# Will this change to a Trainium2 kernel pass its check?

The kernel runs 3 model parts in a row (pythia, gemma, granited) on the 8 cores of one Trainium2 chip. It is written with Tile and Bass and kept as a source tree under src/, which a build step joins into one file. The check builds it, runs it in the instruction-level simulator with the race detector on, and compares the outputs with a reference. The source before the change passes.

## The change

~~~diff
--- a/src/common/columns.py
+++ b/src/common/columns.py
@@ -3,37 +3,31 @@
 from src.common.order import run_script
 from src.common.sums import add_on_dve, add_on_pe
 class Columns:
-    def __init__(self, layer, window, plan, got, residual, output, late, stored_by_all):
-        self.L, self.window, self.plan, self.got, self.residual = layer, window, plan, got, residual
-        self.output, self.stored_by_all = output, stored_by_all
-        widths = [c for regions in plan for region in regions for c in region]
-        self.late = len(widths) - late
+    def __init__(self, layer, window, plan, got, residual, output, late, by_all):
+        self.L, self.window, self.got, self.residual, self.output = layer, window, got, residual, output
+        widths = [c for _, _, split in plan for c in split]
         self.pitch = 2 * CORES * max(widths)
         self.rooms = [max(widths[n::2]) for n in range(2)]
-        self.count, self.last = 0, []
+        self.chunks = []
+        for n, (i, f0, split) in enumerate(plan):
+            region = Region(self, i, f0, sum(split) * CORES, n >= len(plan) - by_all)
+            for k, c in enumerate(split):
+                count = len(self.chunks)
+                self.chunks.append(Chunk(region, count, sum(split[:k]), c, count >= len(widths) - late))
     @staticmethod
     def arrivals(plan):
-        return sum(1 + len(region) for regions in plan for region in regions)
-    def run_tile(self, i, script, matmuls, others):
-        chunks, f0 = [], 0
-        for split in self.plan[i]:
-            region = Region(self, i, f0, sum(split) * CORES)
-            for k, c in enumerate(split):
-                chunks.append(Chunk(region, self.count, sum(split[:k]), c, self.count >= self.late))
-                self.count += 1
-            f0 += region.width
-        of = lambda k: chunks[k : k + 1] if k >= 0 else self.last
+        return sum(1 + len(split) for _, _, split in plan)
+    def run(self, script, matmuls, others):
         run_script(script, {
-            "m": lambda k: [matmuls(chunk) for chunk in of(k)],
-            "s": lambda k: [chunk.scatter() for chunk in of(k)],
-            "r": lambda k: [chunk.reduce() for chunk in of(k)],
-            "g": lambda k: [chunk.region.gather() for chunk in of(k)],
+            "m": lambda k: matmuls(self.chunks[k]),
+            "s": lambda k: self.chunks[k].scatter(),
+            "r": lambda k: self.chunks[k].reduce(),
+            "g": lambda k: self.chunks[k].region.gather(),
             **others,
         })
-        self.last = chunks[-1:]
 class Region:
-    def __init__(self, columns, i, f0, width):
-        self.columns, self.i, self.f0, self.width = columns, i, f0, width
+    def __init__(self, columns, i, f0, width, by_all):
+        self.columns, self.i, self.f0, self.width, self.by_all = columns, i, f0, width, by_all
         self.c, self.slot = width // CORES, f0 // CORES
         self.got, self.every = columns.got[:, i, f0 : f0 + width], columns.output.tile[:, i, f0 : f0 + width]
         self.mine = None
@@ -41,19 +35,19 @@
         columns, c = self.columns, self.c
         columns.window.gather(self.every.rearrange("p (r c) -> p r c", c=c), self.mine[:, 0:c], GATHER)
         where = slice(self.i * P, (self.i + 1) * P), slice(self.f0, self.f0 + self.width)
-        by_all = self.i == len(columns.plan) - 1 and self.f0 >= columns.stored_by_all
-        columns.window.behind_arrival(columns.output.store(where, self.every, by_all))
+        columns.window.behind_arrival(columns.output.store(where, self.every, self.by_all))
 class Chunk:
     def __init__(self, region, n, at, c, late):
         self.region, self.n, self.at, self.c, self.late = region, n, at, c, late
         self.width = c * CORES
         self.got = region.got[:, at * CORES : at * CORES + self.width].rearrange("p (r c) -> p r c", c=c)
-    def of_weight(self, w, f, width):
+    def of_weight(self, w, first, f, width):
         r = self.region
+        f0 = r.f0 - first
         if self.c == r.c:
-            return w[:, r.f0 + f : r.f0 + f + width]
+            return w[:, f0 + f : f0 + f + width]
         ranks = slice(f // self.c, (f + width) // self.c)
-        return w[:, r.f0 : r.f0 + r.width].rearrange("p (r c) -> p r c", c=r.c)[:, ranks, self.at : self.at + self.c]
+        return w[:, f0 : f0 + r.width].rearrange("p (r c) -> p r c", c=r.c)[:, ranks, self.at : self.at + self.c]
     def place_part(self):
         columns = self.region.columns
         self.part = columns.L.place("part", [P, self.width], BF16, self.n % 3 * columns.pitch)
--- a/src/gemma/plan.py
+++ b/src/gemma/plan.py
@@ -15,7 +15,7 @@
     "tables": area(166.25, 3.25, "p_out", "g_late"),
     "x_rows": area(169.5, 2.25, "p_out", "g_late"),
     "sums": area(171.75, 2.75, "p_out", "r2e"),
-    "w_gu0": area(0, 27, "g_attn", "r0c"),
+    "w_gu0": area(0, 27, "p_outb", "r0c"),
     "recv_o": area(27, 18, "g_attn", "g_mid"),
     "part_o": area(45, 9, "g_attn", "g_mid"),
     "xT": area(57.5, 13.5, "g_attn", "g_k"),
--- a/src/gemma/stage_attention.py
+++ b/src/gemma/stage_attention.py
@@ -66,6 +66,5 @@
     L.qT = L.place("qT", [P, 2, NCH, TC], BF16)
     L.kT = L.place("kT", [P, 2, NCH, TC], BF16)
     L.kv_mine = L.place("kv_mine", [P, NCH, 2, TC], BF16)
-    L.loads.until("gate_up00")
     run_script(STEPS, {**TABLE, **others, "open_end": open_first}, L, nc=L.nc)
 
--- a/src/pythia/loads.py
+++ b/src/pythia/loads.py
@@ -2,6 +2,7 @@
 from src.common.stream import Load
 from src.common.weights import Weight, by_partition
 from src.pythia.config import D, FC, HW, K, KT, MIX_TILES, MT, NT, Q, V
+from src.pythia.plan import SPLIT
 HALVES = ((0, KT // 2), (KT // 2, KT))
 UP_CUTS = tuple((k, k + 4) for k in range(0, KT, 4))
 DOWN_CUTS = tuple((m, m + 2) for m in range(0, MT, 2))
@@ -39,9 +40,14 @@
         L.w_up.load(by_partition(L.ins["w_up"])),
     ]
 def late_loads(L):
-    w_o = L.tile("w_o", [P, 3, D], BF16, "w_o")
-    L.w_down = Weight(L, "w_down", D, DOWN_CUTS)
-    down = L.w_down.load(by_partition(L.ins["w_down"]))
-    moves = [(w_o[0 : r1 - r0, n, :], L.ins["w_o"][r0:r1, :]) for n, (r0, r1) in enumerate(MIX_TILES)]
-    return [Load("late", [w_o, *down.tiles], moves + down.moves)]
+    L.w_down, L.w_o = [], []
+    for half in range(2):
+        cols = slice(half * SPLIT, (half + 1) * SPLIT)
+        w_o = L.tile(f"w_o{half}", [P, 3, SPLIT], BF16, f"w_o{half}")
+        w_down = Weight(L, f"w_down{half}", SPLIT, DOWN_CUTS)
+        L.w_o.append(w_o)
+        L.w_down.append(w_down)
+        down = w_down.load(by_partition(L.ins["w_down"])[:, :, cols])
+        moves = [(w_o[0 : r1 - r0, n, :], L.ins["w_o"][r0:r1, cols]) for n, (r0, r1) in enumerate(MIX_TILES)]
+        yield Load(f"late{half}", [w_o, *down.tiles], moves + down.moves)
 
--- a/src/pythia/plan.py
+++ b/src/pythia/plan.py
@@ -15,17 +15,19 @@
     "prob": area(165, 8, "p_attn", "p_up"),
     "pt": area(173, 4, "p_attn", "p_up"),
     "qkt": area(177, 8, "p_norm", "p_up"),
-    "mixt": area(185, 3, "p_attn", "p_out"),
+    "mixt": area(185, 3, "p_attn", "p_outb"),
     "mix": area(188, 1.25, "p_attn", "p_up"),
     "tables": area(189.25, 3.75, "p_norm", "p_up"),
-    "small": area(193, 13.75, "p_norm", "p_out"),
-    "w_down": area(0, 50, "p_up", "p_out"),
-    "w_o": area(127.5, 15, "p_up", "p_out"),
-    "hid": area(142.5, 10, "p_up", "p_out"),
-    "xbs": area(50, 5, "p_out"),
-    "xs": area(55, 2.5, "p_out"),
-    "got": area(57.5, 20, "p_out"),
-    "part": area(174.5, 10.5, "p_out"),
+    "small": area(193, 13.75, "p_norm", "p_outb"),
+    "w_down0": area(0, 25, "p_up", "p_out"),
+    "w_o0": area(25, 7.5, "p_up", "p_out"),
+    "w_down1": area(32.5, 25, "p_up", "p_outb"),
+    "w_o1": area(127.5, 7.5, "p_up", "p_outb"),
+    "hid": area(142.5, 10, "p_up", "p_outb"),
+    "xbs": area(135, 5, "p_out", "p_outb"),
+    "xs": area(140, 2.5, "p_out", "p_outb"),
+    "got": area(57.5, 20, "p_out", "p_outb"),
+    "part": area(174.5, 7.5, "p_out", "p_outb"),
     "warming": banks(7, 1, "p_norm"),
     "vectors": banks(0, 1, "p_norm"),
     "angles": banks(4, 1, "p_norm"),
@@ -36,9 +38,11 @@
     "scores": banks(0, 8, "p_attn", "p_up"),
     "mixed": banks(0, 3, "p_attn", "p_up"),
     "up": banks(0, 2, "p_up"),
-    "summed": banks(0, 8, "p_out"),
+    "summed": banks(0, 8, "p_out", "p_outb"),
 }
 SCORES, MIXED = (0, 1, 4, 4), (0, 0, 2, 2)
-CHUNKS = (((224,), (96,)),) * (NT - 1) + (((96,), (112, 64), (32, 16)),)
-WINDOWS = {"out_window": Spec({"got": ("got", [P, NT, D])}, Columns.arrivals(CHUNKS))}
+SPLIT = D // 2
+REGIONS = [(i, 0, (160,)) for i in range(NT)] + [(i, SPLIT, (160,)) for i in range(NT - 1)]
+REGIONS += [(NT - 1, SPLIT, (96,)), (NT - 1, SPLIT + 768, (48, 16))]
+WINDOWS = {"out_window": Spec({"got": ("got", [P, NT, D])}, Columns.arrivals(REGIONS))}
 
--- a/src/pythia/stage_attention.py
+++ b/src/pythia/stage_attention.py
@@ -26,7 +26,7 @@
     run_script(BESIDE_QKV, {**TABLE, "n": mlp_norm}, L, bulk=qkv_woven(L))
 def run_up(L):
     L.copy = L.nc.vector.tensor_copy
-    L.stream.follow("pythia", late_loads(L)).until("late")
+    L.stream.follow("pythia", late_loads(L)).until("late1")
     alloc_hid(L)
     run_script(BESIDE_UP, TABLE, L, bulk=up_woven(L))
     up_alone(L)
--- a/src/pythia/stage_out.py
+++ b/src/pythia/stage_out.py
@@ -4,10 +4,10 @@
 from src.common.names import ALU, BF16, CORES, F32, P
 from src.common.pe import accumulate
 from src.pythia.config import D, HW, MIX_TILES, NT
-from src.pythia.plan import CHUNKS
-SCRIPT = "m0 s0 r-1 g-1 m1 s1 r0 g0"
-LAST_SCRIPT = (
-    "m0 s0 r-1 g-1 m1 s1 r0 g0 m2 s2 r1 m3 s3 m4 s4 tx00 tx01 xe00 xe01 r2 g2 tx02 xe02 k0 r3 v0 r4 g4 qa0"
+from src.pythia.plan import REGIONS, SPLIT
+SCRIPT = (
+    "m0 s0 gain m1 s1 r0 g0 m2 s2 r1 g1 m3 half s3 r2 g2 m4 s4 r3 g3 m5 s5 r4 g4 m6 s6 r5 g5 m7 s7 r6 g6 m8 s8 m9 s9 "
+    "tx00 tx01 xe00 xe01 r7 g7 tx02 xe02 k0 r8 v0 r9 g9 qa0"
 )
 def load_residual(L):
     nc, ins = L.nc, L.ins
@@ -18,35 +18,33 @@
     xbs = L.tile("xbs", [P, NT, HW], F32, "xbs")
     bias = L.small("bias_s", [P, HW], F32)
     for tiles in (slice(0, NT - 1), slice(NT - 1, NT)):
-        at = f0 = 0
-        for c in map(sum, CHUNKS[tiles][0]):
+        for _, f0, split in [region for region in REGIONS if region[0] == tiles.start]:
+            c, at = sum(split), f0 // CORES
             cols = bass.ds(pid * c + f0, c)
             L.stream.load(nc.sync, xs[:, tiles, at : at + c], x[:, tiles, cols])
             for n, name in enumerate(("b_o", "b_down")):
                 L.stream.load(nc.sync, bs[:, n, at : at + c], ins[name][cols].partition_broadcast(P))
-            at, f0 = at + c, f0 + c * CORES
         nc.gpsimd.tensor_tensor(out=bias[:], in0=bs[:, 0, :], in1=bs[:, 1, :], op=ALU.add)
         for t in range(NT)[tiles]:
             nc.gpsimd.tensor_tensor(out=xbs[:, t, :], in0=xs[:, t, :], in1=bias[:], op=ALU.add)
 def begin(L):
     L.y = Output.place(L, "y0", [P, NT, D])
     L.open_window("out_window", L.y.tile)
-    L.columns = Columns(L, L.out_window, CHUNKS, L.got, L.xbs, L.y, late=3, stored_by_all=768)
+    L.columns = Columns(L, L.out_window, REGIONS, L.got, L.xbs, L.y, late=3, by_all=2)
     L.next_bank = 2
-def run_tile(L, i, others):
-    L.columns.run_tile(i, SCRIPT if i < NT - 1 else LAST_SCRIPT, lambda chunk: chunk_matmuls(L, chunk), others)
+def run(L, others):
+    L.columns.run(SCRIPT, lambda chunk: chunk_matmuls(L, chunk), others)
 def chunk_matmuls(L, chunk):
-    tok = slice(chunk.region.i * P, (chunk.region.i + 1) * P)
-    part = chunk.place_part()
+    r = chunk.region
+    tok, half = slice(r.i * P, (r.i + 1) * P), r.f0 // SPLIT
+    part, w_o, w_down = chunk.place_part(), L.w_o[half], L.w_down[half]
     w = max(w for w in range(1, 513) if chunk.width % w == 0)
     for f in range(0, chunk.width, w):
         ps = L.bank("summed", (P, w), n=L.next_bank % 8)
         L.next_bank += 1
-        pairs = [
-            (L.mixt[0 : r1 - r0, j, tok], chunk.of_weight(L.w_o[0 : r1 - r0, j, :], f, w))
-            for j, (r0, r1) in enumerate(MIX_TILES)
-        ]
-        pairs += [(hid[:, m_, tok], chunk.of_weight(L.w_down[m], f, w)) for m, (hid, m_) in enumerate(L.hid)]
+        of = lambda rows: chunk.of_weight(rows, half * SPLIT, f, w)
+        pairs = [(L.mixt[0 : r1 - r0, j, tok], of(w_o[0 : r1 - r0, j, :])) for j, (r0, r1) in enumerate(MIX_TILES)]
+        pairs += [(hid[:, m_, tok], of(w_down[m])) for m, (hid, m_) in enumerate(L.hid)]
         accumulate(L.nc, ps[:], pairs)
         L.nc.scalar.copy(part[:, f : f + w], ps[:])
 
--- a/src/schedule.py
+++ b/src/schedule.py
@@ -9,15 +9,17 @@
 from src.pythia import stage_attention as pythia_attention
 from src.pythia import stage_norm as pythia_norm
 from src.pythia import stage_out as pythia_out
-from src.pythia.config import NT
 from src.pythia.plan import WINDOWS
-STAGES = "p_norm p_attn p_up p_out g_attn g_k g_o g_mid g_late g_d0 g_d1 g_d2 g_d3 g_rows".split()
+STAGES = "p_norm p_attn p_up p_out p_outb g_attn g_k g_o g_mid g_late g_d0 g_d1 g_d2 g_d3 g_rows".split()
 STAGES += [f"r{l}{part}" for l in range(3) for part in "abcde"]
 SHARED = {
     "consts": area(206.75, 1, "p_norm", "r2e"),
     "y0": area(77.5, 20, "p_out", "g_attn"),
     "y1": area(161.5, 4.5, "g_late", "r0a"),
 }
+def half(program, gemma):
+    program.arena.enter("p_outb")
+    gemma.loads.until("gate_up00")
 def run(program):
     enter = program.arena.enter
     pythia, gemma, granited = Layer(program, "pythia", WINDOWS), Gemma(program), Granited(program)
@@ -31,11 +33,9 @@
     gemma.load_early()
     pythia_out.begin(pythia)
     gemma.build_early()
-    first = gemma_attention.first_steps(gemma, pythia.y)
-    for i in range(NT):
-        pythia_out.run_tile(pythia, i, first)
-        if i == 0:
-            spread_gain_a(gemma)
+    pythia_out.run(pythia, {
+        **gemma_attention.first_steps(gemma, pythia.y), "gain": lambda: spread_gain_a(gemma), "half": lambda: half(program, gemma),
+    })
     enter("g_attn")
     gemma_attention.run(gemma, {"early": lambda L: granited.load_early()})
     enter("g_d0")
~~~

## Review

The diff moves the start of w_gu0 to p_outb and cuts the Pythia output into regions run by one script. This look, from the hunk in src/common/columns.py, is to show how Chunk places part and waits: which offsets, rotations and counts depend on chunk order?

~~~text
$ cat -n src/common/columns.py | sed -n '1,80p'
1	from src.common.exchange import GATHER, SCATTER
2	from src.common.names import ALU, BF16, CORES, F32, P
3	from src.common.order import run_script
4	from src.common.sums import add_on_dve, add_on_pe
5	class Columns:
6	    def __init__(self, layer, window, plan, got, residual, output, late, stored_by_all):
7	        self.L, self.window, self.plan, self.got, self.residual = layer, window, plan, got, residual
8	        self.output, self.stored_by_all = output, stored_by_all
9	        widths = [c for regions in plan for region in regions for c in region]
10	        self.late = len(widths) - late
11	        self.pitch = 2 * CORES * max(widths)
12	        self.rooms = [max(widths[n::2]) for n in range(2)]
13	        self.count, self.last = 0, []
14	    @staticmethod
15	    def arrivals(plan):
16	        return sum(1 + len(region) for regions in plan for region in regions)
17	    def run_tile(self, i, script, matmuls, others):
18	        chunks, f0 = [], 0
19	        for split in self.plan[i]:
20	            region = Region(self, i, f0, sum(split) * CORES)
21	            for k, c in enumerate(split):
22	                chunks.append(Chunk(region, self.count, sum(split[:k]), c, self.count >= self.late))
23	                self.count += 1
24	            f0 += region.width
25	        of = lambda k: chunks[k : k + 1] if k >= 0 else self.last
26	        run_script(script, {
27	            "m": lambda k: [matmuls(chunk) for chunk in of(k)],
28	            "s": lambda k: [chunk.scatter() for chunk in of(k)],
29	            "r": lambda k: [chunk.reduce() for chunk in of(k)],
30	            "g": lambda k: [chunk.region.gather() for chunk in of(k)],
31	            **others,
32	        })
33	        self.last = chunks[-1:]
34	class Region:
35	    def __init__(self, columns, i, f0, width):
36	        self.columns, self.i, self.f0, self.width = columns, i, f0, width
37	        self.c, self.slot = width // CORES, f0 // CORES
38	        self.got, self.every = columns.got[:, i, f0 : f0 + width], columns.output.tile[:, i, f0 : f0 + width]
39	        self.mine = None
40	    def gather(self):
41	        columns, c = self.columns, self.c
42	        columns.window.gather(self.every.rearrange("p (r c) -> p r c", c=c), self.mine[:, 0:c], GATHER)
43	        where = slice(self.i * P, (self.i + 1) * P), slice(self.f0, self.f0 + self.width)
44	        by_all = self.i == len(columns.plan) - 1 and self.f0 >= columns.stored_by_all
45	        columns.window.behind_arrival(columns.output.store(where, self.every, by_all))
46	class Chunk:
47	    def __init__(self, region, n, at, c, late):
48	        self.region, self.n, self.at, self.c, self.late = region, n, at, c, late
49	        self.width = c * CORES
50	        self.got = region.got[:, at * CORES : at * CORES + self.width].rearrange("p (r c) -> p r c", c=c)
51	    def of_weight(self, w, f, width):
52	        r = self.region
53	        if self.c == r.c:
54	            return w[:, r.f0 + f : r.f0 + f + width]
55	        ranks = slice(f // self.c, (f + width) // self.c)
56	        return w[:, r.f0 : r.f0 + r.width].rearrange("p (r c) -> p r c", c=r.c)[:, ranks, self.at : self.at + self.c]
57	    def place_part(self):
58	        columns = self.region.columns
59	        self.part = columns.L.place("part", [P, self.width], BF16, self.n % 3 * columns.pitch)
60	        return self.part
61	    def scatter(self):
62	        src = self.part[:].rearrange("p (s c) -> p s c", c=self.c)
63	        self.region.columns.window.scatter(self.got, src, SCATTER)
64	    def reduce(self):
65	        r, columns, c = self.region, self.region.columns, self.c
66	        L, nc = columns.L, columns.L.nc
67	        if self.late:
68	            total = L.bank("summed", (P, c), n=self.n % 8)[:]
69	            add_on_pe(nc, total, [L.ident[:]] * CORES, self.got)
70	        else:
71	            scratch = L.small(f"scratch{self.n % 2}", [P, 4, columns.rooms[self.n % 2]], F32)[:, :, 0:c]
72	            total, first = add_on_dve(nc, scratch, self.got)
73	            columns.window.behind_arrival(first)
74	        if r.mine is None:
75	            r.mine = L.small(f"mine{self.n % 3}", [P, columns.residual.shape[-1]], BF16)
76	        residual = columns.residual[:, r.i, r.slot + self.at : r.slot + self.at + c]
77	        nc.vector.tensor_tensor(out=r.mine[:, self.at : self.at + c], in0=total, in1=residual, op=ALU.add)
~~~

Chunk.place_part rotates part over n % 3; Chunk.reduce rotates mine over n % 3 and gives late chunks bank n % 8. Those lines did not show what a stage name does to an area. This look, from the w_gu0 hunk, asks: which other Gemma areas share bytes with the Pythia ones, and until when?

~~~text
$ cat -n src/gemma/plan.py | sed -n '1,80p'
1	from src.common.arena import area, banks
2	from src.common.exchange import Spec
3	from src.common.names import CORES, P
4	from src.gemma.config import DS, NCH, TC
5	AREAS = {
6	    "w_k": area(97.5, 4.5, "p_out", "g_k"),
7	    "w_v": area(102, 4.5, "p_out", "g_k"),
8	    "w_q": area(106.5, 9, "p_out", "g_k"),
9	    "w_o": area(115.5, 9, "p_out", "g_mid"),
10	    "rotary": area(124.5, 2, "p_out", "g_mid"),
11	    "gain_row": area(152.5, 4.5, "p_out", "g_attn"),
12	    "gain_a": area(157, 4.5, "p_out", "g_k"),
13	    "kv_all": area(161.5, 4, "p_out", "g_o"),
14	    "mask": area(165.5, 0.75, "p_out", "g_o"),
15	    "tables": area(166.25, 3.25, "p_out", "g_late"),
16	    "x_rows": area(169.5, 2.25, "p_out", "g_late"),
17	    "sums": area(171.75, 2.75, "p_out", "r2e"),
18	    "w_gu0": area(0, 27, "g_attn", "r0c"),
19	    "recv_o": area(27, 18, "g_attn", "g_mid"),
20	    "part_o": area(45, 9, "g_attn", "g_mid"),
21	    "xT": area(57.5, 13.5, "g_attn", "g_k"),
22	    "qT": area(71, 2, "g_attn", "g_o"),
23	    "kT": area(73, 2, "g_attn", "g_o"),
24	    "kv_mine": area(75, 2, "g_attn", "g_o"),
25	    "h2T0": area(127.5, 4.5, "g_attn", "g_late"),
26	    "h2T": area(132, 13.5, "g_attn", "r1e"),
27	    "a_work": area(174.5, 14, "g_attn", "g_late"),
28	    "q_work": area(193, 4, "g_attn", "g_o"),
29	    "junk": area(147.5, 5, "g_attn"),
30	    "xT_first": area(188.5, 4.5, "p_out", "g_attn"),
31	    "small": area(198.5, 8.25, "g_attn", "r2e"),
32	    "w_gu1a": area(77.5, 13.5, "g_k", "r1c"),
33	    "w_gu1b": area(91, 13.5, "g_o", "r1c"),
34	    "w_gu2a": area(57.5, 13.5, "g_o", "r1e"),
35	    "w_gu2b": area(104.5, 10.5, "g_o", "r1e"),
36	    "w_gu2c": area(147.5, 3, "g_o", "r1e"),
37	    "act0": area(145.5, 1, "g_mid", "g_late"),
38	    "act1": area(145.5, 1.5, "g_rows", "r1e"),
39	    "hid0": area(54.25, 2.25, "g_mid", "g_d3"),
40	    "hid1": area(47.5, 6.75, "g_rows", "r2e"),
41	    "w_down00": area(150.5, 10.25, "g_o", "g_d0"),
42	    "w_down01": area(115.5, 10.25, "g_late", "g_d1"),
43	    "w_down02": area(27, 10.25, "g_late", "g_d2"),
44	    "w_down03": area(37.25, 10.25, "g_late", "g_d3"),
45	    "w_down10": area(77.5, 10.25, "r1d", "r2e"),
46	    "w_down11": area(57.5, 10.25, "r2a", "r2e"),
47	    "w_down12": area(104.5, 10.25, "r2a", "r2e"),
48	    "w_down13": area(132, 10.25, "r2a", "r2e"),
49	    "recv0": area(188.5, 4.5, "g_late", "r2e"),
50	    "recv1": area(87.75, 4.5, "r1d", "r2e"),
51	    "recv2": area(92.25, 4.5, "r1d", "r2e"),
52	    "recv3": area(96.75, 4.5, "r1d", "r2e"),
53	    "part": area(193, 4.5, "g_d0", "r2e"),
54	    "o_mine": area(174.5, 2.25, "g_d0", "r2e"),
55	    "work": area(176.75, 3.5, "g_d0", "r2e"),
56	    "rows2": area(142.25, 4.5, "r2c", "r2e"),
57	    "rows3": area(161.5, 4.5, "r2c", "r2e"),
58	    "acc": banks(0, 4, "p_out", "g_late"),
59	    "turned": banks(4, 2, "p_out", "g_late"),
60	    "short": banks(6, 2, "p_out", "g_late"),
61	    "acc_beside": banks(0, 2, "g_d0", "r2e"),
62	    "turned_beside": banks(2, 1, "g_d0", "r2e"),
63	    "short_beside": banks(3, 1, "g_d0", "r2e"),
64	}
65	GATE_UP = (
66	    ((0, 18, "w_gu0"),), ((0, 9, "w_gu1a"), (9, 18, "w_gu1b")),
67	    ((0, 9, "w_gu2a"), (9, 16, "w_gu2b"), (16, 18, "w_gu2c")),
68	)
69	SCRATCH = {
70	    "junk": {"junk": 1}, "q_work": {"by_cos": 1, "by_sin": 1, "rotated": 4},
71	    "a_work": {
72	        "s": 2, "prob": 2, "probT": 2, "mix_mine": 2, "yg": 2, "junk_y": 1, "h2": 1, "h2_left": 1, "x1t": 3,
73	        "neg_max": 3, "sums": 3, "inv": 3, "st": 4, "su": 4, "r1": 4, "r2": 4,
74	    },
75	}
76	WINDOWS = {
77	    "pair": Spec({
78	        "kv_all": ("kv_all", [P, NCH, 2, 2, TC]),
79	        "x_rows": ("x_rows", [P, NCH, DS]),
80	    }, arrivals=2 * NCH, counted=True),
~~~

The same columns.py lines left open how the w_gu0 load, which the diff moves from run to half, is reached. This look, from gate_up00 and the names first_steps and until in the diff, asks: which lines define, begin and wait for these loads and steps?

~~~text
$ grep -rnE 'gate_up0|w_gu|def until|def follow|first_steps|open_first|def place|def enter|def bank|late_loads|class Stream|def wait_|w_down|w_o\b' src
src/pythia/config.py:28:        "w_o": (ALL_AXES, None),
src/pythia/config.py:31:        "w_down": (ALL_AXES, None),
src/pythia/stage_out.py:46:            (L.mixt[0 : r1 - r0, j, tok], chunk.of_weight(L.w_o[0 : r1 - r0, j, :], f, w))
src/pythia/stage_out.py:49:        pairs += [(hid[:, m_, tok], chunk.of_weight(L.w_down[m], f, w)) for m, (hid, m_) in enumerate(L.hid)]
src/pythia/plan.py:22:    "w_down": area(0, 50, "p_up", "p_out"),
src/pythia/plan.py:23:    "w_o": area(127.5, 15, "p_up", "p_out"),
src/pythia/stage_attention.py:6:from src.pythia.loads import late_loads
src/pythia/stage_attention.py:29:    L.stream.follow("pythia", late_loads(L)).until("late")
src/pythia/loads.py:41:def late_loads(L):
src/pythia/loads.py:42:    w_o = L.tile("w_o", [P, 3, D], BF16, "w_o")
src/pythia/loads.py:43:    L.w_down = Weight(L, "w_down", D, DOWN_CUTS)
src/pythia/loads.py:44:    down = L.w_down.load(by_partition(L.ins["w_down"]))
src/pythia/loads.py:45:    moves = [(w_o[0 : r1 - r0, n, :], L.ins["w_o"][r0:r1, :]) for n, (r0, r1) in enumerate(MIX_TILES)]
src/pythia/loads.py:46:    return [Load("late", [w_o, *down.tiles], moves + down.moves)]
src/pythia/qkv.py:4:def bank(L, at):
src/schedule.py:34:    first = gemma_attention.first_steps(gemma, pythia.y)
src/gemma/config.py:24:        "w_o": (ALL_AXES, None),
src/gemma/config.py:27:        "w_down": (ALL_AXES, None),
src/gemma/layer.py:13:            "part_o ps_sum yg st_mine total r1 r2 h2 h2_left ps_h ps_left x1t x1t_ready ps_u act w_gu w_down part ps_y2 y2"
src/gemma/plan.py:9:    "w_o": area(115.5, 9, "p_out", "g_mid"),
src/gemma/plan.py:18:    "w_gu0": area(0, 27, "g_attn", "r0c"),
src/gemma/plan.py:32:    "w_gu1a": area(77.5, 13.5, "g_k", "r1c"),
src/gemma/plan.py:33:    "w_gu1b": area(91, 13.5, "g_o", "r1c"),
src/gemma/plan.py:34:    "w_gu2a": area(57.5, 13.5, "g_o", "r1e"),
src/gemma/plan.py:35:    "w_gu2b": area(104.5, 10.5, "g_o", "r1e"),
src/gemma/plan.py:36:    "w_gu2c": area(147.5, 3, "g_o", "r1e"),
src/gemma/plan.py:41:    "w_down00": area(150.5, 10.25, "g_o", "g_d0"),
src/gemma/plan.py:42:    "w_down01": area(115.5, 10.25, "g_late", "g_d1"),
src/gemma/plan.py:43:    "w_down02": area(27, 10.25, "g_late", "g_d2"),
src/gemma/plan.py:44:    "w_down03": area(37.25, 10.25, "g_late", "g_d3"),
src/gemma/plan.py:45:    "w_down10": area(77.5, 10.25, "r1d", "r2e"),
src/gemma/plan.py:46:    "w_down11": area(57.5, 10.25, "r2a", "r2e"),
src/gemma/plan.py:47:    "w_down12": area(104.5, 10.25, "r2a", "r2e"),
src/gemma/plan.py:48:    "w_down13": area(132, 10.25, "r2a", "r2e"),
src/gemma/plan.py:66:    ((0, 18, "w_gu0"),), ((0, 9, "w_gu1a"), (9, 18, "w_gu1b")),
src/gemma/plan.py:67:    ((0, 9, "w_gu2a"), (9, 16, "w_gu2b"), (16, 18, "w_gu2c")),
src/gemma/stage_attention.py:6:from src.gemma.stage_down import open_first
src/gemma/stage_attention.py:36:def enter_k(L):
src/gemma/stage_attention.py:40:def enter_o(L):
src/gemma/stage_attention.py:46:    for key in ("gate_up21", "gate_up22", "w_down00"):
(76 lines in all)
~~~

The Gemma plan begins acc, turned and short (banks 0 to 7) at p_out, where summed also holds banks 0 to 7, and recv_o, part_o and xT only at g_attn. This look, from the area and banks names there, asks: how does arena.enter free and order shared bytes?

~~~text
$ cat -n src/common/arena.py | sed -n '1,80p'
1	from itertools import combinations
2	from typing import NamedTuple
3	import concourse.bass as bass
4	from src.common.names import F32, P, size_of
5	KB = 1024
6	SBUF_BYTES = 831 * 256
7	BANK = 2048
8	PSUM_BYTES = 8 * BANK
9	DMA_ALIGN = 256
10	class Area(NamedTuple):
11	    start: int
12	    size: int
13	    first: str
14	    last: str
15	    banks: bool = False
16	    def meets(self, other):
17	        return self.start < other.start + other.size and other.start < self.start + self.size
18	def area(start_kb, size_kb, first, last=None):
19	    return Area(int(start_kb * KB), int(size_kb * KB), first, last or first)
20	def banks(start, count, first, last=None):
21	    return Area(start * BANK, count * BANK, first, last or first, banks=True)
22	class Arena:
23	    def __init__(self, tc, stages, plans):
24	        self.tc, self.order = tc, {stage: n for n, stage in enumerate(stages)}
25	        self.areas = {(owner, name): a for owner, plan in plans.items() for name, a in plan.items()}
26	        self.now, self.stage = 0, stages[0]
27	        self.check()
28	    def check(self):
29	        for who, a in self.areas.items():
30	            assert a.start + a.size <= (PSUM_BYTES if a.banks else SBUF_BYTES), f"area {who} ends too high"
31	        sbuf = {who: a for who, a in self.areas.items() if not a.banks}
32	        for (x, a), (y, b) in combinations(sbuf.items(), 2):
33	            together = self.order[a.first] <= self.order[b.last] and self.order[b.first] <= self.order[a.last]
34	            assert not (together and a.meets(b)), (
35	                f"areas {x} and {y} are live together and share bytes; free then: "
36	                + str(self.free(max(a.first, b.first, key=self.order.get)))
37	            )
38	    def free(self, stage):
39	        n, at, gaps = self.order[stage], 0, []
40	        live = [a for a in self.areas.values() if not a.banks and self.order[a.first] <= n <= self.order[a.last]]
41	        for a in sorted(live) + [Area(SBUF_BYTES, 0, stage, stage)]:
42	            if a.start > at:
43	                gaps.append((at / KB, (a.start - at) / KB))
44	            at = max(at, a.start + a.size)
45	        return gaps
46	    def __enter__(self):
47	        self._sb = self.tc.tile_pool(name="arena", bufs=1)
48	        self._ps = self.tc.tile_pool(name="banks", bufs=1, space=bass.MemoryType.PSUM)
49	        self.sb, self.ps = self._sb.__enter__(), self._ps.__enter__()
50	        return self
51	    def __exit__(self, *args):
52	        self._ps.__exit__(*args)
53	        self._sb.__exit__(*args)
54	    def enter(self, stage):
55	        assert self.order[stage] >= self.now, stage
56	        self.now, self.stage = self.order[stage], stage
57	    def tile(self, owner, name, shape, dtype, at, bufs):
58	        a = self.areas[owner, name]
59	        assert self.order[a.first] <= self.now <= self.order[a.last], f"{owner}'s area {name} is not live"
60	        slot = -(-size_of(shape, dtype) // BANK) * BANK if a.banks else size_of(shape, dtype)
61	        assert at + bufs * slot <= a.size, f"{owner}'s area {name} is too small"
62	        place = f"{owner}_{name}_{at}"
63	        pool = self.ps if a.banks else self.sb
64	        return pool.tile(list(shape), dtype, name=place, tag=place, bufs=bufs, offset=a.start + at)
65	class Places:
66	    def __init__(self, arena, owner):
67	        self.arena, self.owner, self.shelves = arena, owner, {}
68	    def place(self, area, shape, dtype, at=0, bufs=1):
69	        assert at % 32 == 0, (area, at)
70	        return self.arena.tile(self.owner, area, shape, dtype, at, bufs)
71	    def bank(self, area, shape=(P, 512), dtype=F32, n=0):
72	        return self.arena.tile(self.owner, area, shape, dtype, n * BANK, 1)
73	    def ring(self, area, shape, dtype=F32):
74	        return self.arena.tile(self.owner, area, shape, dtype, 0, self.arena.areas[self.owner, area].size // BANK)
75	    def shelf(self, area):
76	        if area not in self.shelves:
77	            self.shelves[area] = Shelf(self, area)
78	        return self.shelves[area]
79	class Shelf:
80	    def __init__(self, places, area):
~~~

The grep listed enter_k, enter_o and open_first in src/gemma/stage_attention.py, and did not show the definition of first_steps or the load queue. This look, from those lines, asks: what do tx, xe, k, v and qa do, and which loads stand before gate_up00?

~~~text
$ cat -n src/gemma/stage_attention.py | sed -n '1,75p'
1	from src.common.names import BF16, P
2	from src.common.order import run_script
3	from src.gemma import attention, oproj, qkv
4	from src.gemma import stage_up as up
5	from src.gemma.config import MJ, NCH, TC
6	from src.gemma.stage_down import open_first
7	from src.gemma.tables import add_one_to_gains, alloc_rows, take_x_rows
8	TABLE = {
9	    "sq": qkv.step_sq, "rs": qkv.step_rs, "rp": qkv.step_rp, "tx": qkv.step_tx, "xe": qkv.step_xe, "k": qkv.step_k,
10	    "v": qkv.step_v, "kve": qkv.step_kve, "kvx": qkv.step_kvx, "rk": qkv.step_rk, "qa": qkv.step_qa,
11	    "q": qkv.step_q, "rq": qkv.step_rq, "tk": qkv.step_tk, "tq": qkv.step_tq, "ke": qkv.step_ke, "qe": qkv.step_qe,
12	    "s": attention.step_s, "th": attention.step_th, "mm": attention.step_mm, "ex": attention.step_ex,
13	    "pn": attention.step_pn, "tp": attention.step_tp, "pe": attention.step_pe, "a": attention.step_a,
14	    "me": attention.step_me, "o": oproj.step_o, "od": oproj.step_od, "oc": oproj.step_oc, "px": oproj.step_px,
15	    "ap": oproj.step_ap, "ya": oproj.step_ya, "yg": oproj.step_yg, "ts": oproj.step_ts, "ra": oproj.step_ra,
16	    "rb": oproj.step_rb, "x1": oproj.step_x1, "yc": oproj.step_yc, "tz": oproj.step_tz, "rc": oproj.step_rc,
17	    "rd": oproj.step_rd, "h": oproj.step_h, "th2": oproj.step_th2, "he": oproj.step_he, "hx": oproj.step_hx,
18	    "w": up.step_w, "u": up.step_u, "g": up.step_g, "gm": up.step_gm,
19	    "add_one_to_gains": add_one_to_gains, "take_x_rows": take_x_rows, "rows": lambda L: L.open_window("rows"),
20	}
21	STEPS = """
22	sq0 rs0 rp0 kve0 kvx0 tx10 sq1 tx11 xe10 xe11 tx12 rs1
23	xe12 rp1 k1 q0 v1 rq0 qa1 kve1 rk0 kvx1 take_x_rows rows sq2 tx20 tx21 xe20 tx22 q1 xe22 xe21 tq0 tk0 qe0 qa2 ke0
24	rq1 s0 k2 th0 mm0 ex0 tx30 sq3 v2 pn0 rs2 xe30 rp2 tp0 tx31 q2 xe31 pe0 rs3 rk1 kve2 a0 tx32
25	kvx2 me0 tq1 o00 qe1 o01 od00 o02 oc01 o03 od02 tk1 oc03 o04 ke1 o05 xe32 px00 rp3 o06 oc05 s1
26	od06 o07 th1 od04 k3 oc07 mm1 px01 enter_k ex1 v3 pn1 rq2 qa3 kve3 kvx3 add_one_to_gains rk2 tq2 tp1 q3 pe1 qe2 tk2 a1
27	ke2 rq3 me1 enter_o s2 o10 th2 o11 ap0 oc11 mm2 od10 ex2 tq3 o12 o13 ya0 od12 qe3 pn2 ts0 oc13 yg0 o14
28	o15 ra0 tp2 rk3 rb0 oc15 o16 o17 px10 oc17 x10 pe2 tk3 od14 yc0 a2 od16 me2 tz0 ke3 px11 o20 rc0
29	s3 rd0 od20 o21 o22 h0 oc21 o23 th3 o24 th20 mm3 o25 he0 od24 ex3 hx0 pn3 tp3 o26 pe3 od26 oc23
30	o27 oc25 a3 oc27 ap1 me3 px21 o30 ya1 o31 oc31 ts1 o32 ra1 yg1 o33 rb1 od22 oc33 x11 px20 o34
31	o35 od30 yc1 od32 tz1 px30 enter_mid w0 load_third rc1 rd1 h1 g0 oc35 th21 u0 he1 hx1 gm0 o36 od36 ap2 ya2 ts2 o37 ra2
32	w1 rb2 oc37 od34 yg2 px31 x12 yc2 tz2 g1 u1 rc2 rd2 h2 gm1 w2 th22 g2 he2 hx2 u2 gm2 ap3 enter_late ya3 ts3
33	w3 g3 ra3 yg3 rb3 x13 u3 gm3 yc3 tz3 w4 g4 rc3 rd3 h3 u4 gm4 th23 w5 he3 g5 hx3 open_end early u5 gm5 w6 g6 u6 gm6
34	w7 g7 u7 gm7 w8 g8 u8 gm8
35	"""
36	def enter_k(L):
37	    L.exchange.settle_key("x_rows")
38	    L.arena.enter("g_k")
39	    L.loads.until("gate_up10")
40	def enter_o(L):
41	    L.arena.enter("g_o")
42	    L.loads.until("gate_up11")
43	def load_third(L):
44	    section = L.loads.until("gate_up20")
45	    L.stream.hold_section(section, L.h2_arrived, "leave the DMA engines to the exchanges of the first chunk")
46	    for key in ("gate_up21", "gate_up22", "w_down00"):
47	        L.loads.until(key)
48	def enter_mid(L):
49	    L.arena.enter("g_mid")
50	    L.hid = {0: L.place("hid0", [P, MJ, 1, TC], BF16)}
51	def enter_late(L):
52	    for c in (2, 3):
53	        L.exchange.settle_key(("part_o", c))
54	    L.arena.enter("g_late")
55	    for key in ("w_down01", "w_down02", "w_down03"):
56	        L.loads.until(key)
57	TABLE.update({
58	    "enter_k": enter_k, "enter_o": enter_o, "enter_mid": enter_mid, "load_third": load_third, "enter_late": enter_late,
59	})
60	def first_steps(L, y0):
61	    L.x = y0
62	    step = lambda do: lambda *numbers: do(L, *numbers)
63	    return {name: step(TABLE[name]) for name in ("tx", "xe", "k", "v", "qa")}
64	def run(L, others):
65	    alloc_rows(L)
66	    L.qT = L.place("qT", [P, 2, NCH, TC], BF16)
67	    L.kT = L.place("kT", [P, 2, NCH, TC], BF16)
68	    L.kv_mine = L.place("kv_mine", [P, NCH, 2, TC], BF16)
69	    L.loads.until("gate_up00")
70	    run_script(STEPS, {**TABLE, **others, "open_end": open_first}, L, nc=L.nc)
~~~

The bank names acc, turned and short were shown in the plan but not their takers. This look, from gemma.loads in the half function of the diff and src/gemma/layer.py:13 in the grep, asks: how does the Gemma layer build loads and hand out banks during Pythia's output?

~~~text
$ cat -n src/gemma/layer.py | sed -n '1,80p'
1	from src.common.names import BF16, F32
2	from src.common.program import Layer
3	from src.common.rows import RowLayout
4	from src.gemma.loads import all_loads
5	from src.gemma.plan import SCRATCH, WINDOWS
6	from src.gemma.tables import build_mask
7	class Gemma(Layer):
8	    def __init__(self, program):
9	        super().__init__(program, "gemma", WINDOWS)
10	        self.rotary, self.beside = [], ""
11	        for name in (
12	            "xT ps_x ps_kv ps_q rotated ps_rot ps_s s neg_max sums prob ps_p probT ps_o mix_mine ps_y "
13	            "part_o ps_sum yg st_mine total r1 r2 h2 h2_left ps_h ps_left x1t x1t_ready ps_u act w_gu w_down part ps_y2 y2"
14	        ).split():
15	            setattr(self, name, {})
16	    def scratch(self, tag, shape, dtype):
17	        ((area, bufs),) = ((area, tags[tag]) for area, tags in SCRATCH.items() if tag in tags)
18	        return self.shelf(area).tile(tag, shape, dtype, bufs)
19	    def acc(self, shape):
20	        return self.ring("acc" + self.beside, shape, F32)
21	    def turned(self, shape, dtype=BF16):
22	        return self.ring("turned" + self.beside, shape, dtype)
23	    def short(self, shape):
24	        return self.ring("short" + self.beside, shape, F32)
25	    def load_early(self):
26	        self.loads = self.stream.follow("gemma", all_loads(self))
27	        self.loads.until("gains")
28	    def build_early(self):
29	        self.open_window("pair")
30	        build_mask(self)
31	        self.layout = RowLayout(self.nc, self.shelf("sums"), self.shelf("tables"), self.ident)
~~~

The plan showed xT_first beginning at p_out and the full xT at g_attn, but not the code of the steps tx, xe and k. This look, from those step names in the diff's SCRIPT, asks: which columns and banks do the Gemma first steps use?

~~~text
$ cat -n src/gemma/qkv.py | sed -n '1,75p'
1	from src.common.attention import rotate as turn
2	from src.common.names import ACTF, ALU, BF16, F32, P
3	from src.common.norms import inverse_root_pool, mean_plus_eps, square_sum
4	from src.common.pe import accumulate, transposes
5	from src.gemma.config import D, EPS, KD, TC
6	from src.gemma.tables import rotary
7	def step_sq(L, c):
8	    junk = L.scratch("junk", [P, D], BF16)
9	    square_sum(L.nc, junk[:], L.x.tile[:, c, 0:D], L.ss_x[:, c : c + 1])
10	def step_rs(L, c):
11	    mean_plus_eps(L.nc, L.r_x[:, c : c + 1], L.ss_x[:, c : c + 1], D, EPS)
12	def step_rp(L, c):
13	    r = L.r_x[:, c : c + 1]
14	    inverse_root_pool(L.nc, r, r, L.consts.columns[-0.5][:])
15	def step_tx(L, c, g):
16	    tp = L.ps_x[c, g] = L.turned([P, 6, TC])
17	    x = L.x.tile[:, c, 0:D].rearrange("t (p k) -> t k p", k=KD)
18	    transposes(L.nc, [(tp[:, i, :], x[:, 6 * g + i, :]) for i in range(6)], L.ident[:])
19	def step_xe(L, c, g):
20	    if c not in L.xT:
21	        L.xT[c] = L.place("xT", [P, KD, TC], BF16, bufs=3) if c else L.place("xT_first", [P, KD, TC], BF16)
22	    ks = slice(6 * g, 6 * g + 6)
23	    L.nc.vector.tensor_tensor(L.xT[c][:, ks, :], L.ps_x[c, g][:], L.gain_a[:, ks, :], ALU.mult)
24	def project(L, ps, c, w, first=0, end=KD):
25	    pairs = [(L.xT[c][:, k, :], w[k]) for k in range(first, end)]
26	    accumulate(L.nc, ps, pairs, start=(first == 0), stop=(end == KD))
27	def step_k(L, c):
28	    L.ps_kv[c] = L.acc([P, 2, P])
29	    project(L, L.ps_kv[c][:, 0, :], c, L.w_k)
30	def step_v(L, c):
31	    project(L, L.ps_kv[c][:, 1, :], c, L.w_v)
32	def step_kve(L, c):
33	    L.nc.scalar.activation(L.kv_mine[:, c], L.ps_kv[c][:], ACTF.Copy, scale=L.r_x[:, c : c + 1])
34	def step_kvx(L, c):
35	    halves = L.kv_all[:, c].rearrange("p h m f -> p h (m f)")
36	    L.pair.to_pair(halves, L.kv_mine[:, c].rearrange("p m f -> p (m f)"))
37	def rotate(L, c, who, multiply):
38	    by = []
39	    for i, tag in enumerate(("by_cos", "by_sin")):
40	        by.append(L.scratch(tag, [P, 2, P], F32))
41	        multiply(by[i][:], rotary(L, i, c).unsqueeze(1).to_broadcast([P, 2, P]))
42	    rot = L.rotated[who, c] = L.scratch("rotated", [P, 2, P], BF16)
43	    turn(L.nc, *([t[:, half] for half in range(2)] for t in (rot, *by)))
44	def step_rk(L, c):
45	    rotate(L, c, "k", lambda out, table: L.nc.vector.tensor_tensor(
46	        out, L.kv_all[:, c, :, 0, :], table, ALU.mult))
47	def step_qa(L, c):
48	    L.ps_q[c] = L.acc([P, 2, P])
49	    project(L, L.ps_q[c][:], c, L.w_q, end=KD // 2)
50	def step_q(L, c):
51	    project(L, L.ps_q[c][:], c, L.w_q, first=KD // 2)
52	def step_rq(L, c):
53	    rotate(L, c, "q", lambda out, table: L.nc.vector.scalar_tensor_tensor(
54	        out, L.ps_q[c][:], L.r_x[:, c : c + 1], table, ALU.mult, ALU.mult))
55	def transpose_rotated(L, c, who):
56	    tp = L.ps_rot[who, c] = L.turned([P, 2, TC])
57	    transposes(L.nc, [(tp[:, half, :], L.rotated[who, c][:, half, :]) for half in range(2)], L.ident[:])
58	def step_tk(L, c):
59	    transpose_rotated(L, c, "k")
60	def step_tq(L, c):
61	    transpose_rotated(L, c, "q")
62	def step_ke(L, c):
63	    L.nc.vector.tensor_copy(L.kT[:, :, c, :], L.ps_rot["k", c][:])
64	def step_qe(L, c):
65	    L.nc.scalar.copy(L.qT[:, :, c, :], L.ps_rot["q", c][:])
~~~

step_k takes an acc tile that step_v writes again, and the diff puts r8 (summed bank 8 % 8 = 0) between them; whether k0 holds bank 0 is open. This look, from acc in src/gemma/qkv.py:28, asks: which lines take acc, turned, short or ring, and might any precede k0?

~~~text
$ grep -rnE '\.acc\(|\.turned\(|\.short\(|\.ring\(|def spread_gain_a|def build_mask|def add_on_pe|def until|beside = ' src
src/gemma/layer.py:10:        self.rotary, self.beside = [], ""
src/gemma/layer.py:20:        return self.ring("acc" + self.beside, shape, F32)
src/gemma/layer.py:22:        return self.ring("turned" + self.beside, shape, dtype)
src/gemma/layer.py:24:        return self.ring("short" + self.beside, shape, F32)
src/gemma/tables.py:5:def build_mask(L):
src/gemma/tables.py:10:def spread_gain_a(L):
src/gemma/tables.py:11:    ps, raw = L.short([P, KD, 1]), L.shelf("tables").tile("ga_raw", [P, KD], BF16)
src/gemma/attention.py:10:    ps = L.ps_s[c] = L.short([P, 3, TC])
src/gemma/attention.py:38:    tp = L.ps_p[c] = L.turned([P, 3, TC])
src/gemma/attention.py:46:    ps = L.ps_o[c] = L.short([P, 2, TC])
src/gemma/stage_down.py:15:    ps = L.acc([P, DS])
src/gemma/stage_down.py:25:    L.ps_y2[c] = L.short([P, DS])
src/gemma/qkv.py:16:    tp = L.ps_x[c, g] = L.turned([P, 6, TC])
src/gemma/qkv.py:28:    L.ps_kv[c] = L.acc([P, 2, P])
src/gemma/qkv.py:48:    L.ps_q[c] = L.acc([P, 2, P])
src/gemma/qkv.py:56:    tp = L.ps_rot[who, c] = L.turned([P, 2, TC])
src/gemma/stage_up.py:13:        L.ps_u[late, j, m] = L.acc([P, CHUNKS[late], TC])
src/gemma/oproj.py:8:    ps = L.ps_y[c, b] = L.acc([P, DS])
src/gemma/oproj.py:25:    total = L.turned([P, 1], F32)
src/gemma/oproj.py:33:    L.ps_sum[c] = L.short([P, DS])
src/gemma/oproj.py:77:    tp = L.ps_h[c] = L.turned([P, 2, P])
src/gemma/oproj.py:79:    left = L.ps_left[c] = L.short([P, 2, ROWS])
src/common/sums.py:9:def add_on_pe(nc, out, selections, parts, ranks=range(CORES)):
src/common/stream.py:64:    def until(self, key):
src/granited/layer.py:12:        return self.ring("products", [P, 512], F32)
src/granited/project.py:13:        ps = L.ring("keys", [128, 4, 16, 8], BF16)
src/granited/stage_decoder.py:68:        ps = L.ring("products", [B, 128], BF16)
~~~

Arena.tile gives each ring to a Tile pool at a fixed offset, and Arena.check skips banks, so two PSUM areas may share bytes. This look, from pool.tile with its offset there, asks: where does Tile choose a slot and order overlapping tiles?

~~~text
$ grep -rnE 'def tile\(|offset: |offset=|overlap|def release|[Dd]eadlock|cycle' lib/concourse
(library or docs, not printed)
~~~

In src/ the acc takers listed are k, qa, oproj, stage_down and stage_up; of the script's steps k0 comes first, and spread_gain_a takes short. The library grep did not show slot choice. This look, from bufs and offset in Arena.tile, asks: which docs lines tell how pool tiles at shared bytes wait or deadlock?

~~~text
$ grep -rnE '[Dd]eadlock|same bytes|round.robin|explicit offset|bufs=.*(slot|wait)|overlapping (tile|pool|alloc)|last (use|access).*tile' docs
(library or docs, not printed)
~~~

The src/ list places add_on_pe at src/common/sums.py:9 and did not show how it writes the late total. This look, from that line and from Chunk.reduce at columns.py:68-69, asks: which engine writes bank n % 8, so that its place beside k0 and v0 can be settled?

~~~text
$ cat -n src/common/sums.py | sed -n '1,40p'
1	from src.common.names import ALU, CORES
2	from src.common.pe import accumulate
3	def add_on_dve(nc, scratch, parts):
4	    add = lambda out, a, b: nc.vector.tensor_tensor(out=out, in0=a, in1=b, op=ALU.add)
5	    first = add(scratch, parts[:, 0:4, :], parts[:, 4:8, :])
6	    add(scratch[:, 0:2, :], scratch[:, 0:2, :], scratch[:, 2:4, :])
7	    add(scratch[:, 0, :], scratch[:, 0, :], scratch[:, 1, :])
8	    return scratch[:, 0, :], first
9	def add_on_pe(nc, out, selections, parts, ranks=range(CORES)):
10	    ranks = list(ranks)
11	    pairs = [(selections[r], parts[:, r, :]) for r in ranks]
12	    accumulate(nc, out, pairs, start=(ranks[0] == 0), stop=(ranks[-1] == CORES - 1))
~~~

add_on_pe starts an accumulation on the PE in bank n % 8. The docs grep pointed to the Tile page, lines 62, 206 and 265, which mention a deadlock at the compile. This look, from those lines and Arena.tile's offset, asks: what becomes of an older tile still used after a newer one at its bytes?

~~~text
$ cat -n docs/trainium-docs/programming-models/02-tile.md | sed -n '50,100p'
(library or docs, not printed)
~~~

The Tile page showed, in its example with offset=, a write to a tile that waits for the stores of the two earlier tiles on its bytes; it did not show the slot pick in code. The script has r8 between k0 and v0. Does the build refuse the changed kernel as a cycle of waits?

## Verdict

1. The change makes ten chunks, numbered 0 to 9, from four first-half regions, three second-half regions, one more (96) and a split one (48, 16). With late=3, chunks 7, 8 and 9 reduce on the PE in banks n % 8 = 7, 0 and 1 (columns.py:68-69).
2. Weighs most: step_k takes an acc tile (qkv.py:28) and step_v writes its second half (qkv.py:31); step_kve reads it later, in STEPS. acc is banks 0 to 3 (gemma/plan.py:58). The grep of acc takers shows none that the script runs before k0, so bank 0 is likely its slot.
3. Before, the eleven chunks put late totals in banks 0, 1 and 2; bank 0 came at r2, ahead of k0, and r3 and r4 used banks 1 and 2 around v0.
4. Now the order is k0, r8, v0. r8's total in bank 0 must wait for the users of k0's tile, v0 and kve0, which stand behind r8. v0 follows r8 on the PE: a cycle. Arena.check skips banks.
5. r7 in bank 7 and r9 in bank 1 precede qa0, whose acc slot is likely bank 1; the turned tiles take banks 4 and 5. These do not collide.
6. SBUF: w_gu0 (0 to 27) covers w_down0 and part of w_o0, whose matmuls m0 to m3 precede half; Arena.check compares the areas. Open: the load queue behind gate_up00 and the window's arrivals were not read; they weigh less.

Forecast: deadlock.

## The check

~~~text
tile_stack_pythia_gemma_granited.py: 50 modules, 2472 lines
E   concourse.bass_interp.DeadlockException: Deadlock detected!
E   Tile pythia_summed_0_2124 (needed by I-2125, InstMatmult from src/common/pe.py:8) is waiting for a slot of tag 'pythia_summed_0' (without tag= or offset=, a tile's tag is its name) of pool 'banks' (bufs=1); live tiles on the bytes of that tag's free slots: gemma_acc_0_2105.
E   If tiles on the same bytes must be live at the same time, give one of them other bytes, for example with offset= or a larger ring window.
Core 0 deadlocked waiting for tile slot pythia_summed_0_2124 (space=PSUM, bytes=262144, tag=Some("pythia_summed_0_banks_98")) in I-2125
(cores stuck: [0]; every core's waits and its program are in check.log)
1 failed
~~~

## Finding the cause

The build's message names gemma_acc_0_2105 and pythia_summed_0_2124 on one bank, which confirms the cycle. The load queue behind gate_up00 stayed open. This look, from src/common/stream.py:64 in the until grep, asks: does until load earlier keys in order, and can it hold the queue at the new place?

~~~text
$ cat -n src/common/stream.py | sed -n '1,80p'
1	from collections import deque
2	from contextlib import contextmanager
3	from src.common.order import behind
4	LANES = 16
5	PACED = 8
6	class Load:
7	    def __init__(self, key, tiles, moves, pace=0):
8	        self.key, self.moves, self.pace = key, moves, pace
9	        self.tiles = tiles if isinstance(tiles, list) else [tiles]
10	class Stream:
11	    def __init__(self, tc):
12	        self.tc, self.nc = tc, tc.nc
13	        self.ring = deque(tc.alloc_semaphore(f"lane{n}") for n in range(LANES))
14	        self.seen = []
15	    def take(self, n):
16	        lanes = [self.ring[i] for i in range(n)]
17	        self.ring.rotate(-n)
18	        return lanes
19	    @contextmanager
20	    def section(self, name):
21	        done = {}
22	        with self.tc.tile_critical(name=name, done=done) as section:
23	            yield Section(self, done, section)
24	        self.seen.append(section)
25	    def follow(self, owner, loads):
26	        return LoadList(self, owner, loads)
27	    def load(self, queue, out, in_):
28	        self.seen.append(queue.dma_start(out=out, in_=in_).ins)
29	    def hold_section(self, section, inst, why):
30	        behind(self.tc, section, inst.ins, why)
31	class Section:
32	    def __init__(self, stream, done, critical):
33	        self.stream, self.done, self.critical = stream, done, critical
34	        self.count, self.paced, self.turn = {}, None, 0
35	    def issue(self, load):
36	        sp, last = self.stream.nc.sync, {}
37	        if load.pace:
38	            self.paced = self.paced or self.stream.take(PACED)
39	        else:
40	            (lane,) = self.stream.take(1)
41	            if lane in self.count:
42	                sp.wait_ge(lane, self.count[lane])
43	        for out, in_ in load.moves:
44	            if load.pace:
45	                lane = self.paced[self.turn % load.pace]
46	                self.turn += 1
47	            if load.pace and lane in self.count:
48	                sp.wait_ge(lane, self.count[lane])
49	            sp.dma_start(out=out, in_=in_).then_inc(lane, 16)
50	            self.count[lane] = last[lane] = self.count.get(lane, 0) + 16
51	        for lane, count in last.items():
52	            self.done.setdefault((lane, count), []).extend(load.tiles)
53	        return last
54	class LoadList:
55	    def __init__(self, stream, owner, loads):
56	        self.stream, self.owner, self.loads = stream, owner, iter(loads)
57	        self.tiles, self.sections = {}, 0
58	    def issue(self, name, loads):
59	        with self.stream.section(f"{self.owner}_{name}") as section:
60	            for load in loads:
61	                section.issue(load)
62	        self.tiles.update((load.key, load.tiles[0]) for load in loads)
63	        return section.critical
64	    def until(self, key):
65	        loads = []
66	        while not loads or loads[-1].key != key:
67	            loads.append(next(self.loads))
68	        return self.issue(key if isinstance(key, str) else "_".join(map(str, key)), loads)
69	    def some(self, n):
70	        self.sections += 1
71	        return self.issue(f"some{self.sections}", [next(self.loads) for _ in range(n)])
72	    def __getitem__(self, key):
73	        return self.tiles[key]
~~~

stream.py showed that until takes keys in order into one critical section on nc.sync, so the moved gate_up00 load adds no bank. The message names acc bank 0 and summed bank 0. This patch asks: does moving the three late totals one bank on let the build and the run finish?

The message names pythia_summed_0_2124, needed by a matmul, waiting for the bytes of the live gemma_acc_0_2105. Chunk.reduce gives a late total bank n % 8 (columns.py:68-69 of the old file). The change leaves ten chunks, so the late ones are 7, 8 and 9 on banks 7, 0 and 1. The new SCRIPT in stage_out.py runs k0, r8, v0. step_k (qkv.py:28) takes the first acc tile, bank 0 (gemma/plan.py:58), and v0 and kve0 still use it. r8 waits for its release, while v0 is behind r8 on the PE, which is a cycle. Before, eleven chunks put the late ones on banks 0, 1 and 2, with bank 0 used at r2 ahead of k0. The new REGIONS in pythia/plan.py shifted those numbers by one.

~~~diff
--- a/src/common/columns.py
+++ b/src/common/columns.py
@@ -59,7 +59,7 @@
         r, columns, c = self.region, self.region.columns, self.c
         L, nc = columns.L, columns.L.nc
         if self.late:
-            total = L.bank("summed", (P, c), n=self.n % 8)[:]
+            total = L.bank("summed", (P, c), n=(self.n + 1) % 8)[:]
             add_on_pe(nc, total, [L.ident[:]] * CORES, self.got)
         else:
             scratch = L.small(f"scratch{self.n % 2}", [P, 4, columns.rooms[self.n % 2]], F32)[:, :, 0:c]
~~~

The build likely passes the bank wait: r7 takes bank 0 before k0, r8 takes bank 1 and r9 bank 2 before qa0 takes bank 1. The check likely passes; what remains unread is the exchange window's arrivals and the order of the load behind m3.

~~~text
tile_stack_pythia_gemma_granited.py: 50 modules, 2472 lines
Relative error of output 0 in the simulator: 3.907e-03
Relative error of output 1 in the simulator: 6.517e-03
Relative error of output 2 in the simulator: 7.707e-03
1 passed
~~~

## Why

With ten chunks in src/pythia/plan.py, Chunk.reduce in src/common/columns.py put the late totals of chunks 7, 8 and 9 in summed banks 7, 0 and 1. The script in src/pythia/stage_out.py has k0, r8, v0: r8's total needed the bytes of the acc tile that k0 took, and v0, written behind r8 on the PE, still writes that tile. The build stopped with pythia_summed_0_2124 waiting for the live gemma_acc_0_2105. With (n + 1) % 8 the check passed; that patch moved all three totals together, while the message names only the pair on bank 0. In these runs, the build failed where a late total took bank 0 between k0 and v0, and passed where the late total on bank 0 came before k0, as in the source before the change.

Read before the verdict: src/common/columns.py:1-80, src/gemma/plan.py:1-80, src/common/arena.py:1-80, src/gemma/stage_attention.py:1-75, src/gemma/layer.py:1-80, src/gemma/qkv.py:1-75, src/common/sums.py:1-40, docs/trainium-docs/programming-models/02-tile.md:50-100.
